# Will this change to a Trainium2 kernel pass its check?

The kernel runs 3 model parts in a row (nomic, lumina, bloom560) on the 8 cores of one Trainium2 chip. It is written with Tile and Bass and kept as a source tree under src/, which a build step joins into one file. The check builds it, runs it in the instruction-level simulator with the race detector on, and compares the outputs with a reference. The source before the change passes.

## The change

~~~diff
--- a/src/lumina/ffn.py
+++ b/src/lumina/ffn.py
@@ -56,7 +56,7 @@
         next(side, None)
     k.t[f"l_hid_free{q % 2}"] = done
     k.section.finish(k.pool, [k.at(f"l_part{q % 2}")], act.now)
-def rows(k, q):
+def rows(k, q, banks=(3, 3)):
     nc, pe, act, dve = k.nc, k.pe, k.act, k.dve
     t0, n = PARTS[q]
     parts, s = k.at(f"l_sum{q}"), k.at("l_s")[:, :, 0 : KB * n]
@@ -70,9 +70,9 @@
     ready = residual(k, q, slice(0, KB), s[:, 0, :], done)[1]
     for half in range(2):
         yield
-        done = turn(k, q, half, 3, ready)
+        done, bank = turn(k, q, half, banks[half], ready), banks[half]
         lane, copy = (act, nc.scalar.copy) if half else (dve, nc.vector.tensor_copy)
-        k.free[3] = lane.do([done], copy, k.at(f"l_rows{q}")[:, 768 * half : 768 * half + 768], k.bank(3, BF)[0:n, 0:768])
+        k.free[bank] = lane.do([done], copy, k.at(f"l_rows{q}")[:, 768 * half : 768 * half + 768], k.bank(bank, BF)[0:n, 0:768])
 def last_rows(k, q):
     nc, pe, act, dve = k.nc, k.pe, k.act, k.dve
     n = PARTS[q][1]
--- a/src/lumina/qkv.py
+++ b/src/lumina/qkv.py
@@ -4,6 +4,7 @@
 from src.common.warm import warm
 from src.lumina.config import EPS, HEADS, KT
 EARLY = 3
+LAG = 3
 def products(k, t, half):
     nc, pe, w = k.nc, k.pe, k.at("l_w")
     b0, z = (0, 2, 6)[t % 3], k.at(f"l_zs{'AB'[half]}")
@@ -38,7 +39,8 @@
     scale = act.do([done, k.t.get(f"l_rs_free{i}")], nc.scalar.activation, rs[:], ln[:], EXP, scale=-0.5)
     raw, a, b = (k.at(f"l_{name}{i}")[:].rearrange("p (h n) e -> p h n e", n=2) for name in ("raw", "ra", "rb"))
     cos, sin = (k.at("l_tabs")[:, n, :, t, :].unsqueeze(1).to_broadcast([128, 3, 2, 64]) for n in range(2))
-    done = rotate(k, raw, a, b, a, cos, sin, k.t[f"l_raw{t}"], k.t.get(f"l_rs_free{i}"))
+    dve.wait(k.t.get(f"l_rs_free{i}"))
+    done = rotate(k, raw, a, b, a, cos, sin, k.t[f"l_raw{t}"], None)
     k.t[f"l_raw_free{i}"] = done
     a, rot = k.at(f"l_ra{i}"), k.at(f"l_rot{i}")
     k.t[f"l_rot{t}"] = k.t[f"l_rs_free{i}"] = pool.do(
@@ -51,19 +53,19 @@
     k.pe.wait(k.t["l_w"], k.t["l_bias"], k.t["l_ones"])
     for t in range(EARLY):
         products(k, t, 0)
-    for t in range(KT + 2):
+    for t in range(KT + LAG):
         if t < KT:
             project_tile(k, t)
             if t == 0:
                 arrived()
-        if t == KT:
+        if t == KT + 1:
             warm(k, 6, 2)
-        if t == KT + 1:
+        if t == KT + 2:
             attention.start(0, 1)
             attention.start(1, 2)
             warm(k, 6, 3)
-        if t > 1:
-            transpose_heads(k, t - 2)
+        if t >= LAG:
+            transpose_heads(k, t - LAG)
         if t < KT:
             rotate_tile(k, t)
 
--- a/src/schedule.py
+++ b/src/schedule.py
@@ -113,11 +113,13 @@
     ffn_part(k, 3, bloom, after(6, l_ffn.rows(k, 2)))
     ex.send("sum3", l_ffn.part(k, 3))
     send_y1(k, ex, 2)
-    ffn_part(k, 4, bloom, drain=bloom, sent="b_part")
+    rows = after(3, l_ffn.rows(k, 3, (3, 4)))
+    ffn_part(k, 4, both(bloom, rows), drain=bloom, sent="b_part")
     ex.send("sum4", l_ffn.part(k, 4))
     ex.send("b_parts", k.at("b_part")[:])
     with section(k, "lumina_rows3", k.act):
-        l_ffn.last_rows(k, 3)
+        for _ in rows:
+            pass
     send_y1(k, ex, 3)
     with section(k, "lumina_rows4"):
         warm(k, 6, 4)
~~~

## Review

The change touches three files: src/lumina/ffn.py, src/lumina/qkv.py and src/schedule.py. This look opens src/lumina/qkv.py in full. Which tiles are double-buffered by i, and which waits protect them when transposes lag by three tiles?

~~~text
$ cat -n src/lumina/qkv.py | sed -n '1,80p'
1	from src.common import heads
2	from src.common.names import ADD, EXP, LN, MUL, SQUARE, X
3	from src.common.rotary import rotate
4	from src.common.warm import warm
5	from src.lumina.config import EPS, HEADS, KT
6	EARLY = 3
7	def products(k, t, half):
8	    nc, pe, w = k.nc, k.pe, k.at("l_w")
9	    b0, z = (0, 2, 6)[t % 3], k.at(f"l_zs{'AB'[half]}")
10	    both = k.bank(b0, n=2)
11	    if half == 0:
12	        pe.wait(k.free[b0], k.free[b0 + 1])
13	    for n in range(2):
14	        cols, out = slice(288 * n, 288 * n + 288), both[:, 224 + 288 * n : 512 + 288 * n]
15	        if half == 0:
16	            nc.tensor.matmul(out, k.at("l_ones")[:], k.at("l_bias")[:, cols], start=True, stop=False)
17	        for i in range(3):
18	            inst = nc.tensor.matmul(out, z[:, t, i * 128 : i * 128 + 128], w[:, 3 * half + i, cols], start=False, stop=half == 1 and i == 2)
19	    return inst, b0, both
20	def project_tile(k, t):
21	    nc, pe, act = k.nc, k.pe, k.act
22	    if t >= EARLY:
23	        products(k, t, 0)
24	    inst, b0, both = products(k, t, 1)
25	    done = pe.tick(inst)
26	    i = t % 2
27	    kq = both[:, 224:608].rearrange("p (n h e) -> p n h e", n=2, e=64)
28	    mixed = lambda ap: ap.rearrange("p (h n) e -> p n h e", n=2)
29	    act.wait(done, k.t.get(f"l_ss_free{i}"), k.t.get(f"l_raw_free{i}"))
30	    k.t[f"l_sq{t}"] = act.tick(nc.scalar.activation(mixed(k.at(f"l_sqh{i}")[:]), kq, SQUARE))
31	    k.t[f"l_raw{t}"] = act.tick(nc.scalar.copy(mixed(k.at(f"l_raw{i}")[:]), kq))
32	    k.free[b0] = k.free[b0 + 1] = act.tick(nc.scalar.copy(k.at("v")[:, t, :, 0:64], both[:, 608:800].rearrange("p (h e) -> p h e", h=HEADS)))
33	def rotate_tile(k, t):
34	    nc, act, dve, pool, i = k.nc, k.act, k.dve, k.pool, t % 2
35	    ss, ln, rs = k.at(f"l_ss{i}"), k.at(f"l_lnh{i}"), k.at(f"l_rs{i}")
36	    k.t[f"l_ss_free{i}"] = summed = dve.do([k.t[f"l_sq{t}"]], nc.vector.tensor_reduce, ss[:], k.at(f"l_sqh{i}")[:], X, ADD)
37	    done = act.do([summed], nc.scalar.activation, ln[:], ss[:], LN, scale=1.0 / 64, bias=k.eps[EPS])
38	    scale = act.do([done, k.t.get(f"l_rs_free{i}")], nc.scalar.activation, rs[:], ln[:], EXP, scale=-0.5)
39	    raw, a, b = (k.at(f"l_{name}{i}")[:].rearrange("p (h n) e -> p h n e", n=2) for name in ("raw", "ra", "rb"))
40	    cos, sin = (k.at("l_tabs")[:, n, :, t, :].unsqueeze(1).to_broadcast([128, 3, 2, 64]) for n in range(2))
41	    done = rotate(k, raw, a, b, a, cos, sin, k.t[f"l_raw{t}"], k.t.get(f"l_rs_free{i}"))
42	    k.t[f"l_raw_free{i}"] = done
43	    a, rot = k.at(f"l_ra{i}"), k.at(f"l_rot{i}")
44	    k.t[f"l_rot{t}"] = k.t[f"l_rs_free{i}"] = pool.do(
45	        [done, scale, k.t.get(f"l_rot_free{i}"), pool.now], nc.gpsimd.tensor_tensor, rot[:], a[:], rs[:].unsqueeze(2).to_broadcast([128, 6, 64]), MUL)
46	def transpose_heads(k, t):
47	    i = t % 2
48	    k.t[f"l_rot_free{i}"], k.t["heads"][t] = heads.transpose(k, k.at(f"l_rot{i}"), True, t, 4 + i, k.t[f"l_rot{t}"])
49	def run(k, arrived, attention):
50	    k.t["heads"] = {}
51	    k.pe.wait(k.t["l_w"], k.t["l_bias"], k.t["l_ones"])
52	    for t in range(EARLY):
53	        products(k, t, 0)
54	    for t in range(KT + 2):
55	        if t < KT:
56	            project_tile(k, t)
57	            if t == 0:
58	                arrived()
59	        if t == KT:
60	            warm(k, 6, 2)
61	        if t == KT + 1:
62	            attention.start(0, 1)
63	            attention.start(1, 2)
64	            warm(k, 6, 3)
65	        if t > 1:
66	            transpose_heads(k, t - 2)
67	        if t < KT:
68	            rotate_tile(k, t)
~~~

src/lumina/qkv.py lines 43-48 pick l_rot by t % 2, while the lag of 3 would put the transpose of tile t-2 after the rotation of tile t. First hazards: l_rot overwritten before its read; the moved wait in rotate; banks 3 and 4 in rows. The rotation lines above show the hand-placed waits but not what do, wait and tick emit. Which files of src define these methods, the bank lookup and the transposing and rotating helpers?

~~~text
$ grep -rnE 'def (do|wait|tick|at|bank|transpose|rotate|now|turn|residual|section|after|both|ffn_part|finish|warm)\b' src
src/schedule.py:81:def after(n, side):
src/schedule.py:89:def both(*sides):
src/schedule.py:129:def ffn_part(k, q, bloom, rows=iter(()), behind=None, drain=iter(()), sent=None):
src/common/warm.py:1:def warm(k, bank, n):
src/common/section.py:13:    def finish(self, lane, tensors, *tickets):
src/common/section.py:17:def section(k, name, by=None):
src/common/arena.py:26:    def at(self, name):
src/common/arena.py:31:    def bank(self, i, dtype=F32, n=1):
src/common/lanes.py:5:    def tick(self, inst):
src/common/lanes.py:9:    def wait(self, *tickets):
src/common/lanes.py:15:    def do(self, tickets, call, *args, **kw):
src/common/lanes.py:19:    def now(self):
src/common/lanes.py:24:    def tick(self, inst):
src/common/linear.py:7:    def at(self, b, col):
src/common/rotary.py:2:def rotate(k, x, a, b, out, cos, sin, ready, free):
src/common/heads.py:10:def transpose(k, rot, both, t, bank, ready):
src/lumina/ffn.py:93:def residual(k, q, blocks, total, done):
src/lumina/ffn.py:100:def turn(k, q, half, bank, ready):
src/lumina/oproj.py:10:def turn(k, received, first, bank, lane):
~~~

The definitions of tick, wait, do and now are at src/common/lanes.py lines 5 to 24. This look opens that file. Does a ticket make any wait beyond an engine's semaphore count, and does a None ticket emit nothing?

~~~text
$ cat -n src/common/lanes.py | sed -n '1,60p'
1	class Lane:
2	    def __init__(self, tc, engine, name):
3	        self.engine, self.name = engine, name
4	        self.sem, self.count, self.seen = tc.alloc_semaphore(name), 0, {}
5	    def tick(self, inst):
6	        inst.then_inc(self.sem, 1)
7	        self.count += 1
8	        return self, self.count
9	    def wait(self, *tickets):
10	        for ticket in tickets:
11	            source, count = ticket or (self, 0)
12	            if self.seen.get(source.name, 0) < count:
13	                self.engine.wait_ge(source.sem, count)
14	                self.seen[source.name] = count
15	    def do(self, tickets, call, *args, **kw):
16	        self.wait(*tickets)
17	        return self.tick(call(*args, **kw))
18	    @property
19	    def now(self):
20	        return self, self.count
21	class Load:
22	    def __init__(self, tc, name):
23	        self.sem, self.name, self.count = tc.alloc_semaphore(name), name, 0
24	    def tick(self, inst):
25	        inst.then_inc(self.sem, 16)
26	        self.count += 16
27	        return self, self.count
~~~

The head transpose is defined at src/common/heads.py line 10. This look opens that file. Which ticket must the PE have before it reads l_rot, and which engines read and write bank 4 + i?

~~~text
$ cat -n src/common/heads.py | sed -n '1,50p'
1	def fill(k):
2	    nc, dve, pool = k.nc, k.dve, k.pool
3	    dve.do([], nc.vector.memset, k.at("qT")[64:128, :, :], 0.0)
4	    zeroed = dve.do([], nc.vector.memset, k.at("kT")[64:128, :, :], 0.0)
5	    pool.do([zeroed, pool.now], nc.gpsimd.memset, k.at("kT")[64:65, :, :], 1.0)
6	    k.t["ones"] = pool.do([pool.now], nc.gpsimd.memset, k.at("v")[:, :, :, 64:65], 1.0)
7	    k.t["zeroed"] = zeroed
8	def clear_max(k):
9	    k.t["zeroed"] = k.pool.do([k.pe.now, k.pool.now], k.nc.gpsimd.memset, k.at("qT")[64:65, :, :], 0.0)
10	def transpose(k, rot, both, t, bank, ready):
11	    nc, pe, cols = k.nc, k.pe, slice(t * 128, t * 128 + 128)
12	    ps = k.bank(bank, rot.dtype)[:, 0:384].rearrange("p (h c) -> p h c", h=3)
13	    pe.wait(ready, k.free[bank])
14	    if both:
15	        for h in range(3):
16	            inst = nc.tensor.transpose(ps[:, h, :], rot[:, 2 * h : 2 * h + 2, :].rearrange("p n e -> p (n e)"), k.ident)
17	        copies = ((k.at("kT")[0:64, :, cols], ps[0:64]), (k.at("qT")[0:64, :, cols], ps[64:128]))
18	    else:
19	        nc.tensor.transpose(ps[:, 0, :], rot[:, 0:2, :].rearrange("p n e -> p (n e)"), k.ident)
20	        inst = nc.tensor.transpose(ps[0:64, 1, :], rot[:, 2, :], k.ident)
21	        copies = ((k.at("kT")[0:64, 0::2, cols], ps[0:64, 0:2]), (k.at("kT")[0:64, 1, cols], ps[64:128, 0]))
22	    done = pe.tick(inst)
23	    first = k.dve.do([done], nc.vector.tensor_copy, *copies[0])
24	    k.free[bank] = last = k.act.do([done, first], nc.scalar.copy, *copies[1])
25	    return done, (first, last)
~~~

The function rotate is defined at src/common/rotary.py line 2 with a free argument that the change passes as None. This look opens that file. Where does free go, and is the moved dve.wait on the same engine as the writer of l_ra?

~~~text
$ cat -n src/common/rotary.py | sed -n '1,40p'
1	from src.common.names import ADD, MUL
2	def rotate(k, x, a, b, out, cos, sin, ready, free):
3	    nc, dve = k.nc, k.dve
4	    halves = lambda ap: [ap[:, :, :, 0:32], ap[:, :, :, 32:64]]
5	    dve.wait(ready)
6	    if cos.shape[3] == 64:
7	        dve.tick(nc.vector.tensor_tensor(a, x, cos, MUL))
8	    else:
9	        wide = lambda ap: ap.rearrange("p h n (two i) -> p (h n) two i", two=2)
10	        dve.tick(nc.vector.tensor_tensor(wide(a), wide(x), cos, MUL))
11	    for to, other, s in zip(halves(b), reversed(halves(x)), halves(sin)):
12	        done = dve.tick(nc.vector.tensor_tensor(to, other, s, MUL))
13	    dve.wait(done, free)
14	    flat = lambda ap: ap.rearrange("p h n e -> p (h n e)")
15	    return dve.tick(nc.vector.tensor_tensor(flat(out), flat(a), flat(b), ADD))
~~~

The functions after, both and ffn_part are at src/schedule.py lines 81, 89 and 129. This look opens that part. At which steps of the feed-forward for part 4 would rows for part 3 run, and what surrounds them?

~~~text
$ cat -n src/schedule.py | sed -n '60,139p'
60	        setup.constants(k)
61	        cache.load_values(k)
62	        attention.run()
63	    ex.send_to_first("y0", k.at("n_y0")[:].rearrange("p h c -> p (h c)"), lambda: store_y0(k, ex))
64	    ex.next_group()
65	    ex.send("mixA", k.at("l_mixA")[:])
66	    ex.send("mixB", k.at("l_mixB")[:])
67	    with section(k, "lumina_oproj"):
68	        l_oproj.run(k)
69	    for q in range(len(PARTS)):
70	        with section(k, f"lumina_h{q}"):
71	            l_oproj.part(k, q)
72	        if q < 2:
73	            send_h(k, ex, q)
74	    ex.send("x16", k.at("b_x16")[:].rearrange("p b t -> p (b t)"))
75	    with section(k, "lumina_wait"):
76	        k.nc.scalar.preload_act_table_set(k.EXP_TANH)
77	        k.stream.open(BEHIND_OPROJ, k.pe.now)
78	        warm(k, 4, 24)
79	def send_h(k, ex, q):
80	    ex.send(f"h2_{q}", k.at(f"l_h{q}")[:].rearrange("p b j -> p (b j)"))
81	def after(n, side):
82	    for _ in range(n):
83	        yield
84	    yield from side
85	def once(n, call):
86	    for _ in range(n):
87	        yield
88	    call()
89	def both(*sides):
90	    while [side for side in sides if next(side, side) is not side]:
91	        yield
92	def lumina_ffn_and_bloom(k, ex):
93	    with section(k, "lumina_ffn0", k.act):
94	        l_ffn.take(k)
95	        l_ffn.hidden(k, 0, once(1, lambda: k.stream.go(None, k.pe.now)))
96	        l_ffn.down(k, 0, iter(()))
97	        k.section.finish(k.pool, [k.at("b_part0")], k.dve.now)
98	    ex.send("b_part0", k.at("b_part0")[:].rearrange("p b t -> p (b t)"))
99	    ex.send("sum0", l_ffn.part(k, 0))
100	    send_h(k, ex, 2)
101	    bloom = after(5, b_attend.steps(k, lambda scored: k.stream.open(BEHIND_SCORES, scored)))
102	    ffn_part(k, 1, bloom, after(7, l_ffn.rows(k, 0)))
103	    ex.send("sum1", l_ffn.part(k, 1))
104	    send_h(k, ex, 3)
105	    send_h(k, ex, 4)
106	    ex.next_group()
107	    ffn_part(k, 2, bloom, after(6, l_ffn.rows(k, 1)), behind=lambda: k.stream.open(BEHIND_H2, k.pe.now), drain=bloom, sent="b_mix")
108	    ex.send("b_mix", k.at("b_mix")[:])
109	    ex.send("sum2", l_ffn.part(k, 2))
110	    send_y1(k, ex, 0)
111	    send_y1(k, ex, 1)
112	    bloom = after(5, b_ffn.steps(k))
113	    ffn_part(k, 3, bloom, after(6, l_ffn.rows(k, 2)))
114	    ex.send("sum3", l_ffn.part(k, 3))
115	    send_y1(k, ex, 2)
116	    ffn_part(k, 4, bloom, drain=bloom, sent="b_part")
117	    ex.send("sum4", l_ffn.part(k, 4))
118	    ex.send("b_parts", k.at("b_part")[:])
119	    with section(k, "lumina_rows3", k.act):
120	        l_ffn.last_rows(k, 3)
121	    send_y1(k, ex, 3)
122	    with section(k, "lumina_rows4"):
123	        warm(k, 6, 4)
124	        l_ffn.last_rows(k, 4)
125	    send_y1(k, ex, 4)
126	    with section(k, "bloom_final"):
127	        final.run(k)
128	    k.nc.scalar.dma_start(k.outs[2][:, :], k.at("b_y2")[:])
129	def ffn_part(k, q, bloom, rows=iter(()), behind=None, drain=iter(()), sent=None):
130	    with section(k, f"lumina_ffn{q}", k.act):
131	        side = both(bloom, rows)
132	        l_ffn.hidden(k, q, side)
133	        if behind:
134	            behind()
135	        l_ffn.down(k, q, side)
136	        for _ in both(rows, drain):
137	            pass
138	        if sent:
139	            k.section.finish(k.pool, [k.at(sent)], k.dve.now)
~~~

The functions residual and turn are at src/lumina/ffn.py lines 93 and 100. This look opens the file in its unchanged form. Which banks do the functions of a part use, and what does rows wait on?

~~~text
$ cat -n src/lumina/ffn.py | sed -n '1,80p'
1	from src.bloom import first
2	from src.common.names import ADD, BF, MUL, TANH
3	from src.lumina.config import FB, KB, PARTS
4	from src.lumina.mod import mod
5	def take(k):
6	    k.t["l_ffn"] = {name: [k.stream.take(f"l_{name}") for _ in range(3)] for name in ("gate", "up", "down")}
7	def weights(k, name, b, f):
8	    units = k.t["l_ffn"][name]
9	    return units[f // 4][:, b, f % 4 * 128 : f % 4 * 128 + 128] if name == "down" else units[b // 4][:, b % 4, f * 128 : f * 128 + 128]
10	def part(k, q):
11	    size = 8 * KB * PARTS[q][1]
12	    return k.at(f"l_part{q % 2}")[:, 0:size].rearrange("p (r c) -> p r c", r=8)
13	def hidden(k, q, side):
14	    nc, pe, act, dve = k.nc, k.pe, k.act, k.dve
15	    x, hid = k.at(f"l_h2_{q}")[:].rearrange("p r (b j) -> p b r j", b=KB), k.at(f"l_hid{q % 2}")
16	    act_free, w = k.t.get(f"l_hid_free{q % 2}"), 8 * PARTS[q][1]
17	    for f in range(FB):
18	        i = f % 2
19	        banks, done = (4 + i, 6 + i), []
20	        tanh, silu = k.at(f"l_tanh{i}")[:, 0:w], k.at(f"l_silu{i}")[:, 0:w]
21	        for bank, name in zip(banks, ("gate", "up")):
22	            ps = k.bank(bank)[:, 0:w]
23	            pe.wait(k.free[bank])
24	            for b in range(KB):
25	                inst = nc.tensor.matmul(ps, weights(k, name, b, f), x[:, b], start=b == 0, stop=b == KB - 1)
26	            done.append(pe.tick(inst))
27	            if bank == banks[0]:
28	                t = act.do([done[0], k.t.get(f"l_tanh{i}")], nc.scalar.activation, tanh, ps, TANH, scale=0.5)
29	                s = k.free[bank] = k.t[f"l_tanh{i}"] = dve.do([t], nc.vector.scalar_tensor_tensor, silu, tanh, 1.0, ps, ADD, MUL)
30	            if f < FB - 1 and (w > 128 or bank == banks[1]):
31	                next(side, None)
32	        if (q, f) == (len(PARTS) - 1, FB - 1):
33	            for unit in k.t["l_ffn"]["gate"] + k.t["l_ffn"]["up"]:
34	                k.stream.release(unit, done[1])
35	        k.free[banks[1]] = k.t["l_hid"] = dve.do([s, done[1], act_free], nc.vector.scalar_tensor_tensor, hid[:, f, 0:w], silu, 0.5, ps, MUL, MUL)
36	    next(side, None)
37	def down(k, q, side):
38	    nc, pe, act = k.nc, k.pe, k.act
39	    n = PARTS[q][1]
40	    w, hid = 8 * n, k.at(f"l_hid{q % 2}")
41	    per, out = 512 // w, part(k, q).rearrange("p r (o j) -> p o r j", o=KB)
42	    pe.wait(k.t["l_hid"])
43	    for o in range(0, KB, per):
44	        left = (KB - o) // per - 1
45	        bank = 7 - left % 4
46	        pe.wait(k.free[bank])
47	        for i in range(per):
48	            for b in range(FB):
49	                inst = nc.tensor.matmul(k.bank(bank)[:, w * i : w * i + w], weights(k, "down", b, o + i), hid[:, b, 0:w], start=b == 0, stop=b == FB - 1)
50	        done = pe.tick(inst)
51	        src = k.bank(bank)[:, 0 : w * per].rearrange("p (o r j) -> p o r j", o=per, r=8)
52	        taken = first.part(k, o, per, src, done) if q == 0 and o < 8 else None
53	        k.free[bank] = act.do([done, taken], nc.scalar.copy, out[:, o : o + per], src)
54	        if left == 2:
55	            k.section.finish(act, [k.arena.psum[2]], act.now)
56	        next(side, None)
57	    k.t[f"l_hid_free{q % 2}"] = done
58	    k.section.finish(k.pool, [k.at(f"l_part{q % 2}")], act.now)
59	def rows(k, q):
60	    nc, pe, act, dve = k.nc, k.pe, k.act, k.dve
61	    t0, n = PARTS[q]
62	    parts, s = k.at(f"l_sum{q}"), k.at("l_s")[:, :, 0 : KB * n]
63	    for i in range(4):
64	        dve.do([], nc.vector.tensor_tensor, s[:, i, :], parts[:, i, :], parts[:, i + 4, :], ADD)
65	        if i % 2:
66	            yield
67	    for i, m in ((0, 2), (1, 3), (0, 1)):
68	        done = dve.do([dve.now], nc.vector.tensor_tensor, s[:, i, :], s[:, i, :], s[:, m, :], ADD)
69	    yield
70	    ready = residual(k, q, slice(0, KB), s[:, 0, :], done)[1]
71	    for half in range(2):
72	        yield
73	        done = turn(k, q, half, 3, ready)
74	        lane, copy = (act, nc.scalar.copy) if half else (dve, nc.vector.tensor_copy)
75	        k.free[3] = lane.do([done], copy, k.at(f"l_rows{q}")[:, 768 * half : 768 * half + 768], k.bank(3, BF)[0:n, 0:768])
76	def last_rows(k, q):
77	    nc, pe, act, dve = k.nc, k.pe, k.act, k.dve
78	    n = PARTS[q][1]
79	    parts, w, sums, ready = k.at(f"l_sum{q}"), KB // 2 * n, [], []
80	    for half in range(2):
~~~

heads.py line 13 waits on ready and k.free alone. This look opens src/common/section.py. Does a section add any order among engines inside it, and what does finish declare?

~~~text
$ cat -n src/common/section.py | sed -n '1,60p'
1	from contextlib import contextmanager
2	class Section:
3	    def __init__(self, k):
4	        self.k, self.done, self.listed, self.counts = k, {}, set(), {}
5	    def mark(self, lane, tensors):
6	        if lane.name not in self.k.marks:
7	            self.k.marks[lane.name] = self.k.tc.alloc_semaphore(f"mark_{lane.name}")
8	        sem = self.k.marks[lane.name]
9	        self.counts[sem] = self.counts.get(sem, 0) + 1
10	        lane.engine.nop().then_inc(sem, 1)
11	        self.done[sem, self.counts[sem]] = [t[:] for t in tensors]
12	        self.listed |= {t.name for t in tensors}
13	    def finish(self, lane, tensors, *tickets):
14	        lane.wait(*tickets)
15	        self.mark(lane, tensors)
16	@contextmanager
17	def section(k, name, by=None):
18	    k.section, lane = s, by = Section(k), by or k.pool
19	    with k.tc.tile_critical(name=name, done=s.done):
20	        yield
21	        lane.wait(k.pe.now, k.act.now, k.dve.now, k.pool.now)
22	        aps = (getattr(x, "bass_ap", None) for inst in k.nc.cur_bb.bb.instructions for x in (*inst.ins, *inst.outs))
23	        used = {ap.tensor.name for ap in aps if ap is not None} - s.listed
24	        s.mark(lane, [t for t in (*k.arena.tensors.values(), *k.arena.psum) if t.name in used])
~~~

The feed-forward part is q = 4 and rows would handle q = 3, with sizes from PARTS. Where are PARTS, FB, KB, MOST and OWN set for lumina, so that the steps before part 4 ends can be counted?

~~~text
$ grep -rnE '^(PARTS|FB|KB|D|OWN|MOST|HEADS|QT|.*PARTS =|.*FB.*=)' src/lumina/config.py
13:KB = D // 128
14:FB = 4
15:HEADS = 3
16:QT = KT = 8
18:OWN = 128
19:PARTS = ((0, 16), (16, 32), (48, 32), (80, 32), (112, 16))
20:MOST = max(n for _, n in PARTS)
~~~

At the end of a section, src/common/section.py line 21 makes one lane wait for PE, Act, DVE and Pool; section.py itself places no other wait except those that finish is given. This look opens src/schedule.py lines 1 to 60. In which section does l_qkv run sit?

~~~text
$ cat -n src/schedule.py | sed -n '1,60p'
1	from src.bloom import attend as b_attend
2	from src.bloom import cache, final, setup
3	from src.bloom import ffn as b_ffn
4	from src.common import consts, heads
5	from src.common.arena import SLAB
6	from src.common.core import Core
7	from src.common.exchange import Exchange
8	from src.common.names import BF
9	from src.common.plan import BEHIND_H2, BEHIND_OPROJ, BEHIND_SCORES, loads, whole
10	from src.common.section import section
11	from src.common.warm import warm
12	from src.lumina import attend as l_attend
13	from src.lumina import ffn as l_ffn
14	from src.lumina import fold, mod, z
15	from src.lumina import inputs as l_inputs
16	from src.lumina import oproj as l_oproj
17	from src.lumina import qkv as l_qkv
18	from src.lumina.config import PARTS
19	from src.nomic import attend, ffn, inputs, oproj, output, qkv
20	def nomic(k, ex):
21	    with section(k, "nomic_attention"):
22	        inputs.load_weights(k)
23	        inputs.load(k)
24	        consts.fill(k)
25	        consts.load(k)
26	        heads.fill(k)
27	        fold.fill(k)
28	        k.stream.feed()
29	        l_inputs.load(k)
30	        warm(k, 7, 10)
31	        attention = attend.attention(k)
32	        qkv.run(k, lambda: mod.silu(k, 6), lambda: (consts.table(k, 4), attention.start(0, 2)))
33	        attention.run()
34	    ex.send("n_mix", k.at("n_send")[:])
35	    with section(k, "modulation"):
36	        mod.product(k, 5)
37	    ex.send("mod", k.at("l_own")[:])
38	    with section(k, "nomic_tail", k.dve):
39	        k.nc.scalar.preload_act_table_set(k.EXP_LN)
40	        heads.clear_max(k)
41	        l_inputs.tables(k)
42	        warm(k, 7, 4)
43	        oproj.run(k)
44	        ffn.run(k)
45	        z.run(k)
46	    ex.send("zA", k.at("l_zA")[:].rearrange("p b c -> p (b c)"))
47	    with section(k, "nomic_rows"):
48	        fold.split_bias(k)
49	        output.run(k)
50	    ex.send("zB", k.at("l_zB")[:].rearrange("p b c -> p (b c)"))
51	    with section(k, "bloom_keys"):
52	        cache.keys(k, 0)
53	    store_own_y0(k)
54	def lumina(k, ex):
55	    with section(k, "lumina_attention", k.dve):
56	        attention = l_attend.attention(k)
57	        l_qkv.run(k, lambda: k.stream.go("b_qk", k.pe.now), attention)
58	        k.section.finish(k.pool, [k.at(n) for n in ("l_zsA", "l_zsB", "l_w")], k.pe.now)
59	        setup.load(k)
60	        setup.constants(k)
~~~

Section bodies use raw instructions with hand-placed waits, and the open question is whether the library adds ordering inside tile_critical. Which pages of docs describe a critical section?

~~~text
$ grep -rnE 'tile_critical|race detector|race_detect|happens.before|vector clock' docs
(library or docs, not printed)
~~~

The pages of docs point to docs/trainium-docs/programming-models/02-tile.md for critical sections. This look opens that page. Does the library order engines inside a critical section?

~~~text
$ cat -n docs/trainium-docs/programming-models/02-tile.md | sed -n '112,160p'
(library or docs, not printed)
~~~

By page 02-tile.md line 118, Tile places no wait between two instructions of one critical body, so there the order of Pool's writes and the PE's reads of l_rot rests on the hand-placed waits. Does the check report the unordered accesses to l_rot?

## Verdict

1. The change raises the transpose lag from two tiles to three in src/lumina/qkv.py, moves a DVE wait earlier, and starts the rows of part 3 in the section of part 4.
2. Before, step t emitted transpose t-2 ahead of rotation t, so the ticket l_rot_free at line 45 covered the previous reader of l_rot (two buffers, i = t % 2).
3. Now step t emits transpose t-3, then rotation t. Rotation 2 writes l_rot0 on Pool while l_rot_free0 is still None; transpose 0 comes in step 3. Rotation 3 finds no ticket in l_rot_free1 either; from rotation 4 on the ticket is that of transpose t-4, not t-2.
4. Nothing else orders them: transpose 0 on PE waits for l_rot0's first write and bank 4 (heads.py line 13); products of tile 3 wait for bank tickets of tile 0. By page 02-tile.md line 118, Tile places no wait between two instructions of one critical body.
5. l_ra: the moved DVE wait precedes the first write in rotate, which closes it.
6. Rows: part 4 gives seven steps, of which after(3) spends three, and the seventh runs residual; the turns on banks 3 and 4 fall in lumina_rows3, after psum[2] was marked finished at ffn.py line 55. sum3 is sent earlier, as sum2 is for part 3.
7. The l_rot overwrite weighs most and comes out as a data race between Pool and PE.

Forecast: data race.

## The check

~~~text
tile_stack_nomic_lumina_bloom560.py: 45 modules, 1802 lines
E   concourse.bass_interp.WorkerRaceCondition: Worker process crashed during simulation: 1 (exit code 1), 2 (exit code 1), 3 (exit code 1), 4 (exit code 1), 5 (exit code 1), 6 (exit code 1), 7 (exit code 1), 8 (exit code 1)
E   Worker 1 raised bass_rust.RaceCondition: Single-core race (core 0)
E   WRITE(timed_kernel/l_rot0_2833) without proper synchronization with prior op READ(timed_kernel/l_rot0_2833) which is PE instruction #1356, but this WRITE is only synchronized with PE instructions through #1341.
E   Prior Instruction I-2919 :  PE Matmult wait:S[pool]>=20 out=[dt.bfloat16@banks4_set:[[2048, 128], [1, 128]]] in=[dt.bfloat16@timed_kernel/ident_136_set:[[128, 128], [1, 128]], dt.bfloat16@timed_kernel/l_rot0_2833_set:[[384, 128], [1, 128]]] start_tensor_calc=True stop_tensor_calc=True is_transpose=True tile_size=(128, 128) tile_position=(0, 0)  layer=timed_kernel
E   Current Instruction I-2898 :  PL TensorTensor wait:S[pool]>=21 out=[dt.bfloat16@timed_kernel/l_rot0_2833_set:[[384, 128], [1, 384]]] in=[dt.bfloat16@timed_kernel/l_ra0_2825_set:[[384, 128], [1, 384]], dt.float32@timed_kernel/l_rs0_2818_set:[[6, 128], [1, 6], [0, 64]]] op=AluOpType.mult  update:S[pool]++1 layer=timed_kernel
E   Prior READ AP: PhysicalAccessPattern(ap=[[384, 128], [1, 128]], offset=0, dtype=dt.bfloat16, dynamic_ap_info=None, memref='timed_kernel/l_rot0_2833', memsetref='timed_kernel/l_rot0_2833_set', shape_register=None, bass_ap=None)
E   Current WRITE AP: PhysicalAccessPattern(ap=[[384, 128], [1, 384]], offset=0, dtype=dt.bfloat16, dynamic_ap_info=None, memref='timed_kernel/l_rot0_2833', memsetref='timed_kernel/l_rot0_2833_set', shape_register=None, bass_ap=None)
E   Shadow view of prior READ:1879
E   Shadow view of current WRITE:1858
E   Prior Instruction Traceback:
E     File "test_sim_stack_nomic_lumina_bloom560.py", line 1161, in test_tile_stack_nomic_lumina_bloom560
E       _rtest()
E     File "test_sim_stack_nomic_lumina_bloom560.py", line 867, in test_tile_stack_nomic_lumina_bloom560
E       _ret = tile_stack_nomic_lumina_bloom560_kernel(tc, ins, outs)
E     File "src/main.py:8, in tile_stack_nomic_lumina_bloom560_kernel
E       schedule__run(tc, ins, outs)
E     File "src/schedule.py:177, in schedule__run
E       schedule__lumina(k, ex)
E     File "src/schedule.py:57, in schedule__lumina
E       lumina_qkv__run(k, lambda: k.stream.go("b_qk", k.pe.now), attention)
E     File "src/lumina/qkv.py:68, in lumina_qkv__run
E       lumina_qkv__transpose_heads(k, t - lumina_qkv__LAG)
E     File "src/lumina/qkv.py:50, in lumina_qkv__transpose_heads
E       k.t[f"l_rot_free{i}"], k.t["heads"][t] = common_heads__transpose(k, k.at(f"l_rot{i}"), True, t, 4 + i, k.t[f"l_rot{t}"])
E     File "src/common/heads.py:16, in common_heads__transpose
E       inst = nc.tensor.transpose(ps[:, h, :], rot[:, 2 * h : 2 * h + 2, :].rearrange("p n e -> p (n e)"), k.ident)
E   Current Instruction Traceback:
E     File "test_sim_stack_nomic_lumina_bloom560.py", line 1161, in test_tile_stack_nomic_lumina_bloom560
E       _rtest()
E     File "test_sim_stack_nomic_lumina_bloom560.py", line 867, in test_tile_stack_nomic_lumina_bloom560
E       _ret = tile_stack_nomic_lumina_bloom560_kernel(tc, ins, outs)
E     File "src/main.py:8, in tile_stack_nomic_lumina_bloom560_kernel
E       schedule__run(tc, ins, outs)
E     File "src/schedule.py:177, in schedule__run
E       schedule__lumina(k, ex)
E     File "src/schedule.py:57, in schedule__lumina
E       lumina_qkv__run(k, lambda: k.stream.go("b_qk", k.pe.now), attention)
E     File "src/lumina/qkv.py:70, in lumina_qkv__run
E       lumina_qkv__rotate_tile(k, t)
E     File "src/lumina/qkv.py:46, in lumina_qkv__rotate_tile
...
E     File "src/common/lanes.py:17, in do
E       return self.tick(call(*args, **kw))
E   caused by RuntimeError: in instruction I-2898: OpDebugInfo(OpDebugInfoData { op_name: None, tensorizer_id: None, filename: Some("tile_stack_nomic_lumina_bloom560.py"), lineno: Some(61), bass_funcname: Some("common_lanes__Lane.do"), kernel_name: Some("test_tile_stack_nomic_lumina_bloom560:timed_kernel"), 
E   (The other workers' errors are in this exception's `raised`, and on stderr.)
1 failed
~~~

## Finding the cause

The detector reports Pool's write of l_rot0 at I-2898 against the transpose read at I-2919, PE instruction 1356, while that write is ordered only through PE instruction 1341. This look opens the changed src/lumina/qkv.py. What are the exact lines that index l_rot and its free ticket?

~~~text
$ cat -n src/lumina/qkv.py | sed -n '33,72p'
33	    k.free[b0] = k.free[b0 + 1] = act.tick(nc.scalar.copy(k.at("v")[:, t, :, 0:64], both[:, 608:800].rearrange("p (h e) -> p h e", h=HEADS)))
34	def rotate_tile(k, t):
35	    nc, act, dve, pool, i = k.nc, k.act, k.dve, k.pool, t % 2
36	    ss, ln, rs = k.at(f"l_ss{i}"), k.at(f"l_lnh{i}"), k.at(f"l_rs{i}")
37	    k.t[f"l_ss_free{i}"] = summed = dve.do([k.t[f"l_sq{t}"]], nc.vector.tensor_reduce, ss[:], k.at(f"l_sqh{i}")[:], X, ADD)
38	    done = act.do([summed], nc.scalar.activation, ln[:], ss[:], LN, scale=1.0 / 64, bias=k.eps[EPS])
39	    scale = act.do([done, k.t.get(f"l_rs_free{i}")], nc.scalar.activation, rs[:], ln[:], EXP, scale=-0.5)
40	    raw, a, b = (k.at(f"l_{name}{i}")[:].rearrange("p (h n) e -> p h n e", n=2) for name in ("raw", "ra", "rb"))
41	    cos, sin = (k.at("l_tabs")[:, n, :, t, :].unsqueeze(1).to_broadcast([128, 3, 2, 64]) for n in range(2))
42	    dve.wait(k.t.get(f"l_rs_free{i}"))
43	    done = rotate(k, raw, a, b, a, cos, sin, k.t[f"l_raw{t}"], None)
44	    k.t[f"l_raw_free{i}"] = done
45	    a, rot = k.at(f"l_ra{i}"), k.at(f"l_rot{i}")
46	    k.t[f"l_rot{t}"] = k.t[f"l_rs_free{i}"] = pool.do(
47	        [done, scale, k.t.get(f"l_rot_free{i}"), pool.now], nc.gpsimd.tensor_tensor, rot[:], a[:], rs[:].unsqueeze(2).to_broadcast([128, 6, 64]), MUL)
48	def transpose_heads(k, t):
49	    i = t % 2
50	    k.t[f"l_rot_free{i}"], k.t["heads"][t] = heads.transpose(k, k.at(f"l_rot{i}"), True, t, 4 + i, k.t[f"l_rot{t}"])
51	def run(k, arrived, attention):
52	    k.t["heads"] = {}
53	    k.pe.wait(k.t["l_w"], k.t["l_bias"], k.t["l_ones"])
54	    for t in range(EARLY):
55	        products(k, t, 0)
56	    for t in range(KT + LAG):
57	        if t < KT:
58	            project_tile(k, t)
59	            if t == 0:
60	                arrived()
61	        if t == KT + 1:
62	            warm(k, 6, 2)
63	        if t == KT + 2:
64	            attention.start(0, 1)
65	            attention.start(1, 2)
66	            warm(k, 6, 3)
67	        if t >= LAG:
68	            transpose_heads(k, t - LAG)
69	        if t < KT:
70	            rotate_tile(k, t)
~~~

The plan of nomic places its work from the same start as lumina's front, at src/common/plan.py lines 26 and 28. This look opens src/nomic/plan.py. Does a third l_rot behind the front area fall on nomic bytes that are still needed?

~~~text
$ cat -n src/nomic/plan.py | sed -n '1,30p'
1	from src.common.arena import end, pack
2	from src.common.names import BF, F32
3	from src.common.stream import matrix
4	from src.nomic.config import FB, KB, KT, OWN, QT
5	def work(at):
6	    keep = pack(at, ("n_own", (80, 2, 768), BF), ("n_ownT", (128, KB, OWN), BF))
7	    front = pack(
8	        end(keep), ("n_cos", (128, KT, 32), BF), ("n_sin", (128, KT, 2, 32), BF), ("n_sinr", (128, KT, 32), BF), *((f"n_{n}{i}", (128, 6, 64), BF) for i in range(2) for n in ("raw", "rb", "rot")),
9	        ("n_xT", (128, KB, KT * 128), BF), ("n_x0", (128, 5, 768), BF), ("n_x1", (128, 5, 768), BF),
10	    )
11	    attn = pack(end(keep), ("n_mix", (128, QT, 192), BF), ("n_send", (96, 8, OWN), BF), ("n_pT0", (128, KT, 384), BF), ("n_pT1", (128, KT, 384), BF))
12	    tail = pack(
13	        attn["n_pT0"].at, ("n_res", (128, KB, OWN), F32), ("n_ln", (128, OWN), F32), ("n_r", (128, OWN), F32), ("n_y0T", (128, KB, OWN), BF),
14	        ("n_c", (128, KB, OWN), F32), ("n_sq", (128, KB, OWN), BF), ("n_xb", (128, KB, OWN), BF),
15	        ("n_hid", (128, FB, OWN), BF), *((f"n_{n}{i}", (128, 3, OWN), F32) for i in range(2) for n in ("tanh", "silu")),
16	        ("n_y0", (80, 2, 768), BF),
17	    )
18	    return {**keep, **front, **attn, **tail}
19	def loads(ins):
20	    ffn = []
21	    for c in range(3):
22	        for n in ("gate", "up"):
23	            ffn += matrix(f"n_{n}", ins[f"nomic_w_{n}"][:, c * 1024 : c * 1024 + 1024], 2, 1024)
24	    return matrix("n_o", ins["nomic_w_o"], 8, 256, 96), ffn + matrix("n_down", ins["nomic_w_down"], 8, 256)
~~~

The attention class ends beyond line 80 of src/common/attn.py, and its exponentials write l_pT0 and l_pT1 over the front area by src/lumina/plan.py line 21. This look opens the remaining lines. Is the first exponential emitted after the last transpose?

~~~text
$ cat -n src/common/attn.py | sed -n '74,110p'
74	    def run(self):
75	        n, pe = len(self.items), self.l.pe
76	        for _ in self.scores[0]:
77	            warm(self.k, 5, 1)
78	        scores = self.begin_scores(1)
79	        self.max_rows(0)
80	        for i in range(n):
81	            values = self.value_steps(i - 1) if i else iter(())
82	            pe.wait(self.rows)
83	            for b in range(self.kt):
84	                if b == self.kt - 1 and i + 1 < n:
85	                    for _ in scores:
86	                        pass
87	                    scores = self.begin_scores(i + 2)
88	                    self.max_rows(i + 1)
89	                self.exp_step(i, b)
90	                if b < self.kt - 1:
91	                    next(scores, None)
92	                if b % 2:
93	                    next(values, None)
94	                if i == n - 1 and b % 2 == 0:
95	                    warm(self.k, 2, 1)
96	            for _ in values:
97	                pass
98	        for _ in self.value_steps(n - 1):
99	            pass
100	    def begin_scores(self, i):
101	        scores = self.scores.get(i, iter(()))
102	        for _ in range(3):
103	            next(scores, None)
104	        return scores
~~~

The attention lines emit the scores of item 0 ahead of the first exp_step, and the score of item 0 waits on all head tickets of its chunks; the nomic plan shows no printed name that lumina attention reads in l_pT1's bytes. A third l_rot goes behind l_rs1. Does the check pass with three buffers indexed by t % 3?

The detector names Pool's write of l_rot0 (I-2898, src/lumina/qkv.py line 46) and the PE transpose that reads l_rot0 (I-2919, src/common/heads.py line 16). LAG = 3 moved transpose t-2 behind rotation t, while l_rot still has two buffers chosen by t % 2. At step 2, rotation 2 writes l_rot0 before transpose 0 is emitted in step 3, so l_rot_free0 is still None; rotation 3 finds no ticket either, and from rotation 4 on the ticket is that of transpose t-4 instead of t-2. Tile places no wait between two instructions of one critical body, and no hand-placed wait orders the pair. With three buffers chosen by t % LAG, rotation t reuses the buffer of transpose t-3, which the same step emits just before.

~~~diff
--- a/src/lumina/plan.py
+++ b/src/lumina/plan.py
@@ -17,6 +17,7 @@
         *((f"l_{n}{i}", s, t) for i in range(2) for n, s, t in (
             ("raw", (128, 6, 64), BF), ("ra", (128, 6, 64), BF), ("rb", (128, 6, 64), BF), ("rot", (128, 6, 64), BF),
             ("sqh", (128, 6, 64), BF), ("ss", (128, 6), F32), ("lnh", (128, 6), F32), ("rs", (128, 6), F32))),
+        ("l_rot2", (128, 6, 64), BF),
     )
     attn = pack(at, ("l_pT0", (128, KT, 512), BF), ("l_pT1", (128, KT, 512), BF))
     tail = pack(
--- a/src/lumina/qkv.py
+++ b/src/lumina/qkv.py
@@ -42,12 +42,12 @@
     dve.wait(k.t.get(f"l_rs_free{i}"))
     done = rotate(k, raw, a, b, a, cos, sin, k.t[f"l_raw{t}"], None)
     k.t[f"l_raw_free{i}"] = done
-    a, rot = k.at(f"l_ra{i}"), k.at(f"l_rot{i}")
+    a, rot = k.at(f"l_ra{i}"), k.at(f"l_rot{t % LAG}")
     k.t[f"l_rot{t}"] = k.t[f"l_rs_free{i}"] = pool.do(
-        [done, scale, k.t.get(f"l_rot_free{i}"), pool.now], nc.gpsimd.tensor_tensor, rot[:], a[:], rs[:].unsqueeze(2).to_broadcast([128, 6, 64]), MUL)
+        [done, scale, k.t.get(f"l_rot_free{t % LAG}"), pool.now], nc.gpsimd.tensor_tensor, rot[:], a[:], rs[:].unsqueeze(2).to_broadcast([128, 6, 64]), MUL)
 def transpose_heads(k, t):
-    i = t % 2
-    k.t[f"l_rot_free{i}"], k.t["heads"][t] = heads.transpose(k, k.at(f"l_rot{i}"), True, t, 4 + i, k.t[f"l_rot{t}"])
+    i = t % LAG
+    k.t[f"l_rot_free{i}"], k.t["heads"][t] = heads.transpose(k, k.at(f"l_rot{i}"), True, t, 4 + t % 2, k.t[f"l_rot{t}"])
 def run(k, arrived, attention):
     k.t["heads"] = {}
     k.pe.wait(k.t["l_w"], k.t["l_bias"], k.t["l_ones"])
~~~

The race on l_rot likely disappears, since rotation t now waits for transpose t-3 before it reuses the buffer, and the kernel likely passes. The rows of part 3 on banks 3 and 4 remain the next place to look if it does not.

~~~text
tile_stack_nomic_lumina_bloom560.py: 45 modules, 1803 lines
Relative error of output 0 in the simulator: 3.199e-03
Relative error of output 1 in the simulator: 3.838e-03
Relative error of output 2 in the simulator: 6.012e-03
1 passed
~~~

The fix was run again with one part left out at a time (lines of the changed kernel):
- src/lumina/plan.py:20: needed; without it: E   KeyError: 'l_rot2'
- src/lumina/qkv.py:45: needed; without it: E   concourse.bass_interp.WorkerRaceCondition: Worker process crashed during simulation: 1 (exit code 1), 2 (exit code 1), 3 (exit code 1), 4 (exit code 1), 5 (exit code 1), 6 (exit code 1), 8 (exit c
- src/lumina/qkv.py:47: not needed, the check passes without it.
- src/lumina/qkv.py:49: needed; without it: E   concourse.bass_interp.WorkerRaceCondition: Worker process crashed during simulation: 1 (exit code 1), 2 (exit code 1), 3 (exit code 1), 4 (exit code 1), 5 (exit code 1), 6 (exit code 1), 7 (exit c

What is left of the fix, which passes:

~~~diff
--- a/src/lumina/plan.py
+++ b/src/lumina/plan.py
@@ -17,6 +17,7 @@
         *((f"l_{n}{i}", s, t) for i in range(2) for n, s, t in (
             ("raw", (128, 6, 64), BF), ("ra", (128, 6, 64), BF), ("rb", (128, 6, 64), BF), ("rot", (128, 6, 64), BF),
             ("sqh", (128, 6, 64), BF), ("ss", (128, 6), F32), ("lnh", (128, 6), F32), ("rs", (128, 6), F32))),
+        ("l_rot2", (128, 6, 64), BF),
     )
     attn = pack(at, ("l_pT0", (128, KT, 512), BF), ("l_pT1", (128, KT, 512), BF))
     tail = pack(
--- a/src/lumina/qkv.py
+++ b/src/lumina/qkv.py
@@ -42,12 +42,12 @@
     dve.wait(k.t.get(f"l_rs_free{i}"))
     done = rotate(k, raw, a, b, a, cos, sin, k.t[f"l_raw{t}"], None)
     k.t[f"l_raw_free{i}"] = done
-    a, rot = k.at(f"l_ra{i}"), k.at(f"l_rot{i}")
+    a, rot = k.at(f"l_ra{i}"), k.at(f"l_rot{t % LAG}")
     k.t[f"l_rot{t}"] = k.t[f"l_rs_free{i}"] = pool.do(
         [done, scale, k.t.get(f"l_rot_free{i}"), pool.now], nc.gpsimd.tensor_tensor, rot[:], a[:], rs[:].unsqueeze(2).to_broadcast([128, 6, 64]), MUL)
 def transpose_heads(k, t):
-    i = t % 2
-    k.t[f"l_rot_free{i}"], k.t["heads"][t] = heads.transpose(k, k.at(f"l_rot{i}"), True, t, 4 + i, k.t[f"l_rot{t}"])
+    i = t % LAG
+    k.t[f"l_rot_free{i}"], k.t["heads"][t] = heads.transpose(k, k.at(f"l_rot{i}"), True, t, 4 + t % 2, k.t[f"l_rot{t}"])
 def run(k, arrived, attention):
     k.t["heads"] = {}
     k.pe.wait(k.t["l_w"], k.t["l_bias"], k.t["l_ones"])
~~~

## Why

With LAG = 3 in src/lumina/qkv.py and l_rot still chosen by t % 2, rotation 2 on Pool writes l_rot0 in step 2, while transpose 0, which reads it on the PE, is emitted in step 3. No ticket for that read exists yet; RaceCondition named a Pool write and a PE transpose read of l_rot0. Adding l_rot2 and choosing by t % LAG passed, also with line 47 left as it was. The DVE and Act copies after transpose t-3 (src/common/heads.py lines 23-24), ahead of rotation t's work there, likely give the order; no run isolates them. With two buffers at lag two and three at lag three, the transpose of a buffer's tile was emitted before the overwriting rotation and the check passed; with two at lag three it came after, and the check raced.

Read before the verdict: src/lumina/qkv.py:1-80, src/common/lanes.py:1-60, src/common/heads.py:1-50, src/common/rotary.py:1-40, src/schedule.py:60-139, src/lumina/ffn.py:1-80, src/common/section.py:1-60, src/schedule.py:1-60, docs/trainium-docs/programming-models/02-tile.md:112-160.
